# Will this change to a Trainium2 kernel pass its check?

The kernel runs 3 model parts in a row (ditxl, bertb, codegen350) on the 8 cores of one Trainium2 chip. It is written with Tile and Bass and kept as a source tree under src/, which a build step joins into one file. The check builds it, runs it in the instruction-level simulator with the race detector on, and compares the outputs with a reference. The source before the change passes.

## The change

~~~diff
--- a/src/common/attn.py
+++ b/src/common/attn.py
@@ -105,22 +105,22 @@
         maximum(k, a, 1, i)
         t_tile(k, a, 0, i)
         exp(k, a, 0, i)
+        if i == 0 and first:
+            first()
+        if i == 2 and second:
+            second()
         if i:
             pv(k, a, 0, i - 1)
-    if first:
-        first()
+    if third:
+        third()
     row(k, a, 1, 0)
     empty_row(k, a, 1, 0, k.dve)
     pv(k, a, 0, n - 1)
     row(k, a, 1, 1)
     empty_row(k, a, 1, 1, k.dve)
-    if second:
-        second()
     for i in range(n):
         t_tile(k, a, 1, i)
         exp(k, a, 1, i)
-        if i == 1 and third:
-            third()
         if i:
             pv(k, a, 1, i - 1)
         else:
--- a/src/ditxl/heads.py
+++ b/src/ditxl/heads.py
@@ -8,7 +8,7 @@
 def run(k):
     a, s, pe = heads(k), k.s, k.pe
     tile = lambda i: (attn.s_tile(k, a, 0, i), attn.maximum(k, a, 0, i))
-    b0, b1 = a.o_banks
+    bank = a.o_banks[1]
     qkv.tokens(k)
     columns.columns(k, 4)
     qkv.turn(k, 0)
@@ -28,5 +28,8 @@
     attn.row(k, a, 0, 0)
     attn.empty_row(k, a, 0, 0, k.act)
     pe.wait_ge(s.qv_act, 2)
-    attn.second_half(k, a, lambda: mod.second_sums(k, b1), lambda: mod.second_rest(k, b1), lambda: (columns.second_biases(k), mod.second_rows(k, b0)))
+    mod.second_sums(k, bank)
+    attn.second_half(
+        k, a, lambda: mod.second_rest(k, bank), lambda: (columns.second_biases(k), mod.second_rows(k, bank)),
+        lambda: pe.wait_ge(s.md_dve, 9))
 
--- a/src/ditxl/mod.py
+++ b/src/ditxl/mod.py
@@ -82,11 +82,11 @@
     rest(k, k.bank(bank), k.t.d_wm2b, c.M2, c.WM2 + 1, k.t.d_m2, 4)
 def second_rows(k, bank):
     t = k.t
-    k.pe.wait_ge(k.s.at_mix, 2)
     rows(k, k.bank(bank), c.M2, t.d_m2, t.d_m2r, 4, 7)
     exchange.gather(k, t.d_m2a[:], t.d_m2r[:], k.s.x_m2, "R b f -> S b R f")
 def second_total(k, bank):
     t, s, dve = k.t, k.s, k.dve
+    k.pe.wait_ge(s.at_mix, 2)
     total(k, bank, c.M2, t.d_m2a, s.x_m2, 7)
     b = t.d_cols
     dve.wait_ge(s.md_pe, 7)
~~~

## Review

The change moves the second modulation work earlier and puts its rows on the second o bank. What do the lines of src/common/attn.py show of s_tile, exp, row and empty_row, with the semaphores each waits for?

~~~text
$ cat -n src/common/attn.py | sed -n '1,80p'
1	from src.common.kernel import ACT, ALU, AX
2	class Heads:
3	    def __init__(self, n, e, aug, scale, slots, o_banks, qT, kT, vA, pT, nmax, rec, mix, base):
4	        self.n, self.e, self.aug, self.scale, self.slots, self.o_banks = n, e, aug, scale, slots, o_banks
5	        self.qT, self.kT, self.vA, self.pT, self.nmax, self.rec, self.mix = qT, kT, vA, pT, nmax, rec, mix
6	        self.b = base
7	def slot(k, a, r):
8	    return k.bank(a.slots[r % 3], 2 if a.n > 4 else 1)
9	def spans(a):
10	    return [(x, min(512, 128 * a.n - x)) for x in range(0, 128 * a.n, 512)]
11	def s_tile(k, a, h, i):
12	    s, pe, n, b = k.s, k.pe, a.n, a.b
13	    if h == 0 and i >= 3:
14	        pe.wait_ge(s.at_max, b["max"] + i - 2)
15	    elif h == 1 and i == 0:
16	        pe.wait_ge(s.at_max, b["max"] + n - 1)
17	    elif h == 1 and i == 1:
18	        pe.wait_ge(s.at_row, b["row"] + 1 + (n > 4))
19	    elif h == 1:
20	        pe.wait_ge(s.at_exp, b["exp"] + i - 1)
21	    r = i if h == 0 else n + 1 + 2 * i
22	    ps = slot(k, a, r)
23	    for x, w in spans(a):
24	        last = pe.matmul(ps[:, x : x + w], a.qT[h][:, 128 * i : 128 * i + 128], a.kT[h][:, x : x + w], start=True, stop=True)
25	    last.then_inc(s.at_pe, 1)
26	def maximum(k, a, h, i):
27	    s, dve, n = k.s, k.dve, a.n
28	    r = i if h == 0 else n + 1 + 2 * i
29	    dve.wait_ge(s.at_pe, a.b["pe"] + seen(a, r))
30	    dve.reduce_max(a.nmax[:, h * n + i : h * n + i + 1], slot(k, a, r)[:, : 128 * n], axis=AX.X, negate=True).then_inc(s.at_max, 1)
31	def parts(a):
32	    return (0, 4, a.n) if a.n > 4 else (0, 0, a.n)
33	def row(k, a, h, p):
34	    s, pe, n, b = k.s, k.pe, a.n, a.b
35	    r = n if h == 0 else 3 * n + 1
36	    first, last = parts(a)[p : p + 2]
37	    if p == 0 and h == 0:
38	        pe.wait_ge(s.at_max, b["max"] + n - 2)
39	    elif p == 0:
40	        pe.wait_ge(s.at_exp, b["exp"] + n - 1)
41	    if first == last:
42	        return
43	    pe.wait_ge(s.at_max, b["max"] + n * h + last)
44	    ps = slot(k, a, r)
45	    for i in range(first, last):
46	        mm = pe.matmul(ps[a.aug : a.aug + 1, 128 * i : 128 * i + 128], a.nmax[:, h * n + i : h * n + i + 1], k.t.ident[:], start=True, stop=True)
47	    mm.then_inc(s.at_pe, 1)
48	def empty_row(k, a, h, p, engine):
49	    n = a.n
50	    r = n if h == 0 else 3 * n + 1
51	    first, last = (128 * x for x in parts(a)[p : p + 2])
52	    if first == last:
53	        return
54	    engine.wait_ge(k.s.at_pe, a.b["pe"] + seen(a, r) - 1 + (p == 1))
55	    out, ps = a.qT[h][a.aug : a.aug + 1, first:last], slot(k, a, r)[a.aug : a.aug + 1, first:last]
56	    done = engine.copy(out, ps) if engine is k.act else engine.tensor_copy(out, ps)
57	    done.then_inc(k.s.at_row, 1)
58	def seen(a, r):
59	    more = a.n > 4
60	    return r + 1 + more * ((r >= a.n) + (r >= 3 * a.n + 1))
61	def t_tile(k, a, h, i):
62	    s, pe, n, b = k.s, k.pe, a.n, a.b
63	    if i == 0:
64	        pe.wait_ge(s.at_row, b["row"] + (h + 1) * (1 + (n > 4)))
65	    if h == 0:
66	        pe.wait_ge(s.at_max, b["max"] + n + i)
67	    elif i == 1:
68	        pe.wait_ge(s.at_exp, b["exp"] + n)
69	    elif i >= 3:
70	        pe.wait_ge(s.at_exp, b["exp"] + n + i - 2)
71	    r = n + 2 + 2 * i if h == 0 else 3 * n + 2 + i
72	    ps = slot(k, a, r)
73	    for x, w in spans(a):
74	        last = pe.matmul(ps[:, x : x + w], a.kT[h][:, 128 * i : 128 * i + 128], a.qT[h][:, x : x + w], start=True, stop=True)
75	    last.then_inc(s.at_pe, 1)
76	def exp(k, a, h, i):
77	    s, act, n = k.s, k.act, a.n
78	    r = n + 2 + 2 * i if h == 0 else 3 * n + 2 + i
79	    act.wait_ge(s.at_pe, a.b["pe"] + seen(a, r))
80	    act.activation(a.pT[:, h, i, :], slot(k, a, r)[:, : 128 * n], ACT.Exp, scale=a.scale).then_inc(s.at_exp, 1)
~~~

These lines show three slots reused in turn; exp waits on ACT for at_pe and increments at_exp. They do not show pv and second_half. What do the remaining lines show, and which wait guards the o banks?

~~~text
$ cat -n src/common/attn.py | sed -n '81,160p'
81	def pv(k, a, h, i):
82	    s, pe, n = k.s, k.pe, a.n
83	    pe.wait_ge(s.at_exp, a.b["exp"] + h * n + i + 1)
84	    w = a.e + 1
85	    o = k.bank(a.o_banks[h])
86	    for j in range(n):
87	        last = pe.matmul(o[:, w * j : w * j + w], a.pT[:, h, i, 128 * j : 128 * j + 128], a.vA[:, i, h, :w], start=i == 0 and j == 0, stop=i == n - 1, skip_group_check=True)
88	    if i == n - 1:
89	        last.then_inc(s.at_pv, 1)
90	def finish(k, a, h):
91	    s, dve, n, w = k.s, k.dve, a.n, a.e + 1
92	    o = k.bank(a.o_banks[h])[:, : n * w].rearrange("p (j w) -> p j w", w=w)
93	    dve.wait_ge(s.at_pv, a.b["pv"] + h + 1)
94	    if h == 1:
95	        dve.wait_ge(s.at_mix, a.b["mix"] + 2)
96	    dve.reciprocal(a.rec[:], o[:, :, a.e : a.e + 1]).then_inc(s.at_mix, 1)
97	    dve.wait_ge(s.at_mix, a.b["mix"] + 2 * h + 1)
98	    dve.tensor_mul(a.mix[:, :, a.e * h : a.e * h + a.e], o[:, :, : a.e], a.rec[:].to_broadcast([128, n, a.e])).then_inc(s.at_mix, 1)
99	def second_half(k, a, first=None, second=None, third=None):
100	    n = a.n
101	    row(k, a, 0, 1)
102	    empty_row(k, a, 0, 1, k.act)
103	    for i in range(n):
104	        s_tile(k, a, 1, i)
105	        maximum(k, a, 1, i)
106	        t_tile(k, a, 0, i)
107	        exp(k, a, 0, i)
108	        if i:
109	            pv(k, a, 0, i - 1)
110	    if first:
111	        first()
112	    row(k, a, 1, 0)
113	    empty_row(k, a, 1, 0, k.dve)
114	    pv(k, a, 0, n - 1)
115	    row(k, a, 1, 1)
116	    empty_row(k, a, 1, 1, k.dve)
117	    if second:
118	        second()
119	    for i in range(n):
120	        t_tile(k, a, 1, i)
121	        exp(k, a, 1, i)
122	        if i == 1 and third:
123	            third()
124	        if i:
125	            pv(k, a, 1, i - 1)
126	        else:
127	            finish(k, a, 0)
128	    pv(k, a, 1, n - 1)
129	    finish(k, a, 1)
~~~

The first lines of attn.py named slots and o_banks without numbers. Which banks does src/ditxl/heads.py give, and in what order does run queue its work?

~~~text
$ cat -n src/ditxl/heads.py | sed -n '1,60p'
1	from src.common import attn
2	from src.ditxl import config as c
3	from src.ditxl import columns, mod, qkv
4	def heads(k):
5	    t = k.t
6	    zero = dict(pe=0, max=0, row=0, exp=0, pv=0, mix=0)
7	    return attn.Heads(c.NT, c.E, c.AUG, c.SCALE, (0, 2, 6), (4, 5), (t.d_qT0, t.d_qT1), (t.d_kT0, t.d_kT1), t.d_vA, t.d_pT, t.d_nmax, t.d_rec, t.d_mix, zero)
8	def run(k):
9	    a, s, pe = heads(k), k.s, k.pe
10	    tile = lambda i: (attn.s_tile(k, a, 0, i), attn.maximum(k, a, 0, i))
11	    b0, b1 = a.o_banks
12	    qkv.tokens(k)
13	    columns.columns(k, 4)
14	    qkv.turn(k, 0)
15	    qkv.empty_turn(k, k.act, 0, 0), qkv.empty_turn(k, k.dve, 1, 0)
16	    qkv.turn(k, 1)
17	    qkv.empty_turn(k, k.act, 0, 1), qkv.empty_turn(k, k.act, 1, 1)
18	    pe.wait_ge(s.qt_dve, 1)
19	    tile(0)
20	    pe.wait_ge(s.qt_act, 2)
21	    tile(1)
22	    pe.wait_ge(s.qt_act, 3)
23	    tile(2)
24	    pe.wait_ge(s.co_dve, 1)
25	    qkv.v(k, 0)
26	    tile(3), tile(4), tile(5)
27	    qkv.v(k, 1)
28	    attn.row(k, a, 0, 0)
29	    attn.empty_row(k, a, 0, 0, k.act)
30	    pe.wait_ge(s.qv_act, 2)
31	    attn.second_half(k, a, lambda: mod.second_sums(k, b1), lambda: mod.second_rest(k, b1), lambda: (columns.second_biases(k), mod.second_rows(k, b0)))
~~~

The diff showed second_rows losing its wait on at_mix. What do second_sums, rows and total in src/ditxl/mod.py write, and what do they wait for?

~~~text
$ cat -n src/ditxl/mod.py | sed -n '1,80p'
1	from src.common import exchange
2	from src.common.kernel import ACT, ALU, BF
3	from src.common.setup import IDENT
4	from src.common.stream import RING
5	from src.ditxl import config as c
6	def cond(k, bank):
7	    t, s = k.t, k.s
8	    k.pe.wait_ge(s.su_pool, IDENT)
9	    k.pe.wait_ge(s.rows_m, 32)
10	    ps = k.bank(bank, dt=BF)[:, :2]
11	    k.pe.transpose(ps, t.d_cond[:], t.ident[:2, :2]).then_inc(s.md_pe, 1)
12	    k.dve.wait_ge(s.md_pe, 1)
13	    k.dve.tensor_copy(t.d_cc[:], ps).then_inc(s.md_dve, 1)
14	    k.act.wait_ge(s.md_dve, 1)
15	    k.act.activation(t.d_th[:], t.d_cc[:], ACT.Tanh, scale=0.5).then_inc(s.md_act, 1)
16	    k.dve.wait_ge(s.md_dve, 1)
17	    k.dve.tensor_scalar(t.d_half[:], t.d_cc[:], 0.5, None, ALU.mult).then_inc(s.md_dve, 1)
18	def silu(k):
19	    t, s = k.t, k.s
20	    k.dve.wait_ge(s.md_dve, 2)
21	    k.dve.wait_ge(s.md_act, 1)
22	    k.dve.scalar_tensor_tensor(t.d_silu[:], t.d_th[:], 1.0, t.d_half[:], ALU.add, ALU.mult).then_inc(s.md_dve, 1)
23	def sums(k, ps, w, blocks, load):
24	    t, s, pe = k.t, k.s, k.pe
25	    pe.wait_ge(k.ring[load % RING], 16 * (load // RING + 1))
26	    pe.wait_ge(s.md_dve, 3)
27	    for b in blocks:
28	        pe.matmul(ps[:, b : b + 1], w[:, 128 * b : 128 * b + 128], t.d_silu[:, 0:1], start=b == 0, stop=False, skip_group_check=True)
29	def rest(k, ps, w, n, load, mine, pe_at):
30	    t, s, pe, dve = k.t, k.s, k.pe, k.dve
31	    pe.wait_ge(k.ring[load % RING], 16 * (load // RING + 1))
32	    for b in range(n):
33	        last = pe.matmul(ps[:, b : b + 1], w[:, 128 * b : 128 * b + 128], t.d_silu[:16, 1:2], start=False, stop=True, skip_group_check=True)
34	    last.then_inc(s.md_pe, 1)
35	    dve.wait_ge(s.md_pe, pe_at + 1)
36	    dve.tensor_copy(mine[:], ps[:, :n]).then_inc(s.md_dve, 1)
37	def rows(k, ps, n, mine, out, pe_at, dve_at):
38	    t, s, pe, dve = k.t, k.s, k.pe, k.dve
39	    pe.wait_ge(s.md_dve, dve_at + 1)
40	    pe.wait_ge(s.su_pool, IDENT + 1)
41	    pe.matmul(ps[:n, :128], mine[:], t.ident_f[:], start=True, stop=True).then_inc(s.md_pe, 1)
42	    dve.wait_ge(s.md_pe, pe_at + 2)
43	    dve.tensor_copy(out[:], ps[:n, :128]).then_inc(s.md_dve, 1)
44	    k.pool.wait_ge(s.md_dve, dve_at + 2)
45	def total(k, bank, n, every, sem, dve_at):
46	    t, s, pe = k.t, k.s, k.pe
47	    pe.wait_ge(sem, exchange.RECV)
48	    pe.wait_ge(s.md_dve, dve_at + 2)
49	    for r in range(8):
50	        last = pe.matmul(k.bank(bank)[:, :n], every[:, r, :], t.ident_f[:n, :n], start=r == 0, stop=r == 7)
51	    last.then_inc(s.md_pe, 1)
52	def first(k, bank):
53	    t, ps = k.t, k.bank(bank)
54	    sums(k, ps, t.d_wm1, range(c.M1), c.WM1)
55	    rest(k, ps, t.d_wm1b, c.M1, c.WM1 + 1, t.d_m1, 1)
56	    rows(k, ps, c.M1, t.d_m1, t.d_m1r, 1, 3)
57	    exchange.gather(k, t.d_m1a[:], t.d_m1r[:], k.s.x_m1, "R b f -> S b R f")
58	def first_total(k, bank):
59	    total(k, bank, c.M1, k.t.d_m1a, k.s.x_m1, 3)
60	def first_columns(k, bank):
61	    t, s, dve = k.t, k.s, k.dve
62	    ps = k.bank(bank)
63	    dve.wait_ge(s.md_pe, 4)
64	    dve.wait_ge(s.b1_dve, 1)
65	    dve.tensor_add(t.d_sh1[:], ps[:, 0:9], t.d_b1[:, 0:9]).then_inc(s.md_dve, 1)
66	    dve.tensor_add(t.d_sc1[:], ps[:, 9:18], t.d_b1[:, 9:18]).then_inc(s.md_dve, 1)
67	def apply_first(k):
68	    t, s, dve, act = k.t, k.s, k.dve, k.act
69	    dve.wait_ge(s.md_dve, 7)
70	    dve.wait_ge(s.ln_ev, c.NT)
71	    act.wait_ge(s.md_dve, 7)
72	    act.wait_ge(s.ln_ev, c.NT)
73	    for j in range(c.KC):
74	        sc, sh = t.d_sc1[:, j : j + 1], t.d_sh1[:, j : j + 1]
75	        if j % 3 == 2:
76	            act.activation(t.d_hT[:, j, :], t.d_xT[:, j, :], ACT.Identity, bias=sh, scale=sc).then_inc(s.md_ha, 1)
77	        else:
78	            dve.tensor_scalar(t.d_hT[:, j, :], t.d_xT[:, j, :], sc, sh, ALU.mult, ALU.add).then_inc(s.md_h, 1)
79	def second_sums(k, bank):
80	    sums(k, k.bank(bank), k.t.d_wm2, range(c.M2), c.WM2)
~~~

heads.py gives slots (0, 2, 6) and o banks (4, 5); mod.py shows each rows with matmul, tensor_copy and a wait of pool ahead of the gather. Hazards to settle: bank 5 contents before second_sums and before pv of head 1; loads and tiles of the modulation used earlier; remote writes into d_m2a; counts of md_dve; engine order. What does the end of mod.py show?

~~~text
$ cat -n src/ditxl/mod.py | sed -n '79,125p'
79	def second_sums(k, bank):
80	    sums(k, k.bank(bank), k.t.d_wm2, range(c.M2), c.WM2)
81	def second_rest(k, bank):
82	    rest(k, k.bank(bank), k.t.d_wm2b, c.M2, c.WM2 + 1, k.t.d_m2, 4)
83	def second_rows(k, bank):
84	    t = k.t
85	    k.pe.wait_ge(k.s.at_mix, 2)
86	    rows(k, k.bank(bank), c.M2, t.d_m2, t.d_m2r, 4, 7)
87	    exchange.gather(k, t.d_m2a[:], t.d_m2r[:], k.s.x_m2, "R b f -> S b R f")
88	def second_total(k, bank):
89	    t, s, dve = k.t, k.s, k.dve
90	    total(k, bank, c.M2, t.d_m2a, s.x_m2, 7)
91	    b = t.d_cols
92	    dve.wait_ge(s.md_pe, 7)
93	    dve.wait_ge(s.co_dve, 3)
94	    dve.tensor_add(t.d_mod[:].rearrange("p m f -> p (m f)"), k.bank(bank)[:, : c.M2], t.d_bm[:]).then_inc(s.md_dve, 1)
95	    dve.wait_ge(s.md_dve, 10)
96	    dve.tensor_mul(t.d_mbo[:], t.d_mod[:, 0, :], b[:, c.B_O : c.B_O + 9]).then_inc(s.md_dve, 1)
97	    dve.tensor_mul(t.d_mbd[:], t.d_mod[:, 3, :], b[:, c.B_DOWN : c.B_DOWN + 9]).then_inc(s.md_dve, 1)
~~~

The q and k projections run ahead of the score tiles, and qkv.v is queued between them and after them. Which banks does src/ditxl/qkv.py fill, and on which engine are they emptied?

~~~text
$ cat -n src/ditxl/qkv.py | sed -n '1,80p'
1	from src.common.kernel import ACT, ALU
2	from src.common.stream import RING
3	from src.ditxl import config as c
4	TILE_BANK = (6, 7, 0, 1, 2, 3)
5	V_BANK = (4, 5)
6	TURN_BANK = ((6, 0), (2, 6))
7	def fixed(k):
8	    t, s, pool = k.t, k.s, k.pool
9	    todo = [(t.d_vA[:, :, :, c.E : c.E + 1], 1.0)] + [(v[64:128, :], 0.0) for v in (t.d_qT0, t.d_kT0, t.d_qT1, t.d_kT1)]
10	    todo += [(v[c.AUG : c.AUG + 1, :], 1.0) for v in (t.d_kT0, t.d_kT1)]
11	    pool.wait_ge(s.su_pool, 9)
12	    for i, (out, value) in enumerate(todo):
13	        pool.wait_ge(s.su_fix, i)
14	        pool.memset(out, value).then_inc(s.su_fix, 1)
15	FIXED = 7
16	def tokens(k):
17	    t, s, pe = k.t, k.s, k.pe
18	    pe.wait_ge(s.w_q, 16)
19	    pe.wait_ge(k.ring[c.WK % RING], 16 * (c.WK // RING + 1))
20	    for j in range(c.KC):
21	        pe.wait_ge((s.md_h, s.md_h, s.md_ha)[j % 3], (2 * (j // 3) + 1, 2 * (j // 3) + 2, j // 3 + 1)[j % 3])
22	        for n in range(c.NT):
23	            last = pe.matmul(k.bank(TILE_BANK[n])[:, :288], t.d_hT[:, j, 128 * n : 128 * n + 128], t.d_wqkv[:, 0:2, j, :], start=j == 0, stop=j == c.KC - 1)
24	            if j == c.KC - 1:
25	                last.then_inc(s.qk_pe, 1)
26	    for n in range(c.NT):
27	        engine, done = ((k.act, s.qk_act), (k.dve, s.qk_dve))[n % 2]
28	        engine.wait_ge(s.qk_pe, n + 1)
29	        src = k.bank(TILE_BANK[n])[:, :288]
30	        (engine.copy(t.d_qk[:, n, :], src) if engine is k.act else engine.tensor_copy(t.d_qk[:, n, :], src)).then_inc(done, 1)
31	def v(k, u):
32	    t, s, pe, act = k.t, k.s, k.pe, k.act
33	    if u == 0:
34	        pe.wait_ge(s.w_v, 16)
35	    ps = k.bank(V_BANK[u])
36	    for i in range(3):
37	        for j in range(c.KC):
38	            n = 128 * (3 * u + i)
39	            last = pe.matmul(ps[:, 144 * i : 144 * i + 144], t.d_hT[:, j, n : n + 128], t.d_wqkv[:, 2, j, :], start=j == 0, stop=j == c.KC - 1)
40	    last.then_inc(s.qv_pe, 1)
41	    act.wait_ge(s.qv_pe, u + 1)
42	    act.copy(t.d_vA[:, 3 * u : 3 * u + 3, :, : c.E], ps[:, :432].rearrange("p (i h e) -> p i h e", i=3, h=2)).then_inc(s.qv_act, 1)
43	def turn(k, h):
44	    t, s, pe = k.t, k.s, k.pe
45	    pe.wait_ge(s.qk_act, 3)
46	    pe.wait_ge(s.qk_dve, 3)
47	    for i in range(2):
48	        if (h, i) == (1, 1):
49	            pe.wait_ge(s.qt_act, 1)
50	        ps = k.bank(TURN_BANK[h][i], 2)
51	        for n in range(c.NT):
52	            at = 144 * i + c.E * h
53	            last = pe.matmul(ps[: c.E, 128 * n : 128 * n + 128], t.d_qk[:, n, at : at + c.E], t.ident[:], start=True, stop=True)
54	        last.then_inc(s.qt_pe, 1)
55	def empty_turn(k, engine, i, h):
56	    t, s = k.t, k.s
57	    out = ((t.d_qT0, t.d_qT1), (t.d_kT0, t.d_kT1))[i][h][: c.E, :]
58	    at = (c.B_Q, c.B_K)[i] + h
59	    ps, bias = k.bank(TURN_BANK[h][i], 2)[: c.E, : c.T], t.d_cols[: c.E, at : at + 1]
60	    engine.wait_ge(s.co_dve, 1)
61	    engine.wait_ge(s.su_fix, FIXED)
62	    engine.wait_ge(s.qt_pe, 2 * h + i + 1)
63	    if engine is k.act:
64	        engine.activation(out, ps, ACT.Identity, bias=bias).then_inc(s.qt_act, 1)
65	    else:
66	        engine.tensor_scalar(out, ps, bias, None, ALU.add).then_inc(s.qt_dve, 1)
~~~

qkv.v accumulates into banks 4 and 5 and act.copy empties each with qv_act, which heads.py awaits at 2 before second_half. So that side of bank 5 is ordered. The diff alters the moment of the gather into d_m2a and of its neighbours. Where in src/ are the d_m2 and d_wm2 tiles and the exchange calls defined and used?

~~~text
$ grep -rnE 'd_m2|d_wm2|d_b2|x_m2|exchange\.|second_|d_rows|d_cols\b' src
src/ditxl/down.py:15:            dve.wait_ge(s.sent_ff, 3 * exchange.SENT)
src/ditxl/down.py:31:            exchange.scatter(k, (t.d_pr0, t.d_pr1)[u][:, :, f, :], t.d_part[:, :, f, :], getattr(s, f"x_ff_{u}{p}"), "R p S m l -> S p R m l", s.sent_ff)
src/ditxl/down.py:39:    pe.wait_ge(getattr(s, f"x_ff_{u}{p}"), exchange.RECV)
src/ditxl/plan.py:9:        ("d_rows", [ROWS, 128], BF, "load", "ln1"), ("d_cols", [128, ROWS], F32, "ln1", "cattn"), ("d_bm", [128, M2], F32, "ln1", "attn"),
src/ditxl/plan.py:10:        ("d_rows1", [M1, 128], BF, "load", "ln1"), ("d_b1", [128, M1], F32, "ln1", "ln1"), ("d_cond", [2, 128], BF, "load", "ln1"), ("d_cc", [128, 2], F32, "ln1", "ln1"),
src/ditxl/plan.py:14:        ("d_m2", [128, M2], F32, "qkv", "attn"), ("d_m2r", [M2, 128], F32, "qkv", "attn"),
src/ditxl/plan.py:24:    w, _ = run(xt[0][3], ("d_wm2", [128, 128 * M2], BF, "qkv", "attn"), ("d_wm2b", [16, 128 * M2], BF, "qkv", "attn"))
src/ditxl/plan.py:41:    blocks, _ = run(mid, ("d_m1a", [M1, 8, 128], F32, "load", "ln1"), ("d_m2a", [M2, 8, 128], F32, "load", "attn"))
src/ditxl/columns.py:8:    k.pe.transpose(ps, t.d_rows1[:], t.ident[: c.M1, : c.M1]).then_inc(s.b1_pe, 1)
src/ditxl/columns.py:16:    k.pe.transpose(ps, t.d_rows[:], t.ident[: c.ROWS, : c.ROWS]).then_inc(s.co_pe, 1)
src/ditxl/columns.py:18:    k.dve.tensor_copy(t.d_cols[:], ps).then_inc(s.co_dve, 1)
src/ditxl/columns.py:19:def second_biases(k):
src/ditxl/columns.py:22:    k.dve.tensor_copy(t.d_bm[:], t.d_cols[:, 0:36]).then_inc(s.co_dve, 1)
src/ditxl/columns.py:24:    k.dve.tensor_scalar(t.d_bm[:, 18:27], t.d_cols[:, 18:27], 1.0, None, ALU.add).then_inc(s.co_dve, 1)
src/ditxl/mod.py:47:    pe.wait_ge(sem, exchange.RECV)
src/ditxl/mod.py:57:    exchange.gather(k, t.d_m1a[:], t.d_m1r[:], k.s.x_m1, "R b f -> S b R f")
src/ditxl/mod.py:79:def second_sums(k, bank):
src/ditxl/mod.py:80:    sums(k, k.bank(bank), k.t.d_wm2, range(c.M2), c.WM2)
src/ditxl/mod.py:81:def second_rest(k, bank):
src/ditxl/mod.py:82:    rest(k, k.bank(bank), k.t.d_wm2b, c.M2, c.WM2 + 1, k.t.d_m2, 4)
src/ditxl/mod.py:83:def second_rows(k, bank):
src/ditxl/mod.py:86:    rows(k, k.bank(bank), c.M2, t.d_m2, t.d_m2r, 4, 7)
src/ditxl/mod.py:87:    exchange.gather(k, t.d_m2a[:], t.d_m2r[:], k.s.x_m2, "R b f -> S b R f")
src/ditxl/mod.py:88:def second_total(k, bank):
src/ditxl/mod.py:90:    total(k, bank, c.M2, t.d_m2a, s.x_m2, 7)
src/ditxl/mod.py:91:    b = t.d_cols
src/ditxl/up.py:10:    pe.wait_ge(getattr(s, f"x_h2_0{p}"), exchange.RECV)
src/ditxl/up.py:22:    act.activation(t.d_hid[:n, m, :], k.bank(bank)[:n, :384], ACT.Gelu_apprx_tanh, bias=t.d_cols[:n, c.B_UP + m : c.B_UP + m + 1]).then_inc(s.up_act, 1)
src/ditxl/up.py:27:            pe.wait_ge(getattr(s, f"x_h2_1{p}"), exchange.RECV)
src/ditxl/load.py:8:    act.dma_start(t.d_rows1[:], g("b_mod")[0 : 2 * c.D].rearrange("(n p) -> n p", p=128)).then_inc(k.s.rows_1, 16)
src/ditxl/load.py:20:    r = t.d_rows
src/ditxl/load.py:47:    issue(k, c.WM2, [(t.d_wm2[:], wm[0:128, one:]), (t.d_wm2b[:], wm[128:144, one:])])
src/ditxl/qkv.py:59:    ps, bias = k.bank(TURN_BANK[h][i], 2)[: c.E, : c.T], t.d_cols[: c.E, at : at + 1]
src/ditxl/heads.py:31:    attn.second_half(k, a, lambda: mod.second_sums(k, b1), lambda: mod.second_rest(k, b1), lambda: (columns.second_biases(k), mod.second_rows(k, b0)))
src/ditxl/out.py:16:    exchange.to_rank0(k, lambda r: k.y0[u][c.L * r : c.L * (r + 1), :], t.d_out[:, u, :], *((s.x_y0_0, s.sent0, s.own0), (s.x_y0_1, s.sent2, s.own2))[u])
src/ditxl/oproj.py:14:        exchange.scatter(k, t.d_mr[:, u], t.d_mix[64 * h : 64 * h + 64], (s.x_mix0, s.x_mix1)[u], "R (S a) j f -> S (a j) R f")
src/ditxl/oproj.py:19:    pe.wait_ge((s.x_mix0, s.x_mix1)[u], exchange.RECV)
src/ditxl/oproj.py:26:    dve.tensor_tensor(t.d_mT[:, u], ps, t.d_cols[:, c.B_V : c.B_V + 9].unsqueeze(2).to_broadcast([128, c.KC, c.L]), ALU.add).then_inc(s.op_dve, 1)
src/ditxl/oproj.py:58:            k.pool.wait_ge(s.sent_h2, exchange.SENT * p)
src/ditxl/oproj.py:60:        exchange.gather(k, (t.d_h2a0, t.d_h2a1)[u][:, :, f, :], t.d_h2[:, u, f, :], getattr(s, f"x_h2_{u}{p}"), "R p k l -> S p R k l", sent=s.sent_h2)
(63 lines in all)
~~~

second_rows lets the pool gather earlier. Where does src/ditxl/plan.py place d_m2a, d_wm2, d_m2, d_m2r and d_bm, and who lies beside them?

~~~text
$ cat -n src/ditxl/plan.py | sed -n '1,53p'
1	from concourse import mybir
2	from src.common.arena import run
3	from src.ditxl.config import D, E, KC, L, M1, M2, NT, ROWS, T
4	BF, F32 = mybir.dt.bfloat16, mybir.dt.float32
5	def columns(at):
6	    col = [128, KC]
7	    return run(
8	        at,
9	        ("d_rows", [ROWS, 128], BF, "load", "ln1"), ("d_cols", [128, ROWS], F32, "ln1", "cattn"), ("d_bm", [128, M2], F32, "ln1", "attn"),
10	        ("d_rows1", [M1, 128], BF, "load", "ln1"), ("d_b1", [128, M1], F32, "ln1", "ln1"), ("d_cond", [2, 128], BF, "load", "ln1"), ("d_cc", [128, 2], F32, "ln1", "ln1"),
11	        ("d_th", [128, 2], F32, "ln1", "ln1"), ("d_half", [128, 2], F32, "ln1", "ln1"), ("d_silu", [128, 2], BF, "ln1", "attn"),
12	        ("d_m1", [128, M1], F32, "ln1", "ln1"), ("d_m1r", [M1, 128], F32, "ln1", "ln1"),
13	        ("d_sh1", col, F32, "ln1", "qkv"), ("d_sc1", col, F32, "ln1", "qkv"),
14	        ("d_m2", [128, M2], F32, "qkv", "attn"), ("d_m2r", [M2, 128], F32, "qkv", "attn"),
15	        ("d_mod", [128, 4, KC], F32, "attn", "cattn"), ("d_mbo", col, F32, "attn", "oproj"), ("d_mbd", col, F32, "attn", "cattn"),
16	        ("d_st", [128, NT, 3, 6], F32, "ln1", "ln1"), ("d_mv", [128, NT, 2], F32, "ln1", "ln1"), ("d_rs", [128, NT], F32, "ln1", "ln1"),
17	        ("d_nmax", [128, 2 * NT], BF, "attn", "attn"), ("d_rec", [128, NT, 1], F32, "attn", "attn"),
18	    )
19	def early(at):
20	    x, at = run(at, ("d_x", [128, NT, D], BF, "load", "ln1"), ("d_xh", [128, 3, D], BF, "ln1", "ln1"))
21	    p, _ = run(x[0][3], ("d_pT", [128, 2, NT, T], BF, "attn", "attn"))
22	    qk, _ = run(x[0][3], ("d_qk", [128, NT, 288], BF, "qkv", "qkv"))
23	    xt, at = run(at, ("d_xT", [128, KC, T], BF, "ln1", "ln1"), ("d_wm1", [128, 128 * M1], BF, "load", "ln1"), ("d_wm1b", [16, 128 * M1], BF, "load", "ln1"))
24	    w, _ = run(xt[0][3], ("d_wm2", [128, 128 * M2], BF, "qkv", "attn"), ("d_wm2b", [16, 128 * M2], BF, "qkv", "attn"))
25	    rest, at = run(
26	        at,
27	        ("d_hT", [128, KC, T], BF, "ln1", "qkv"), ("d_wqkv", [128, 3, KC, 144], BF, "load", "qkv"),
28	        *((f"d_{n}T{h}", [128, T], BF, "load", "attn") for n in "qk" for h in range(2)), ("d_vA", [128, NT, 2, E + 1], BF, "load", "attn"),
29	    )
30	    return x + p + qk + xt + w + rest, at
31	def middle(at):
32	    return run(at, ("d_wo", [128, KC, D], BF, "load", "oproj"), ("d_wup", [128, KC, 576], BF, "load", "boproj"), ("d_wdn", [128, 5, D], BF, "load", "cqkv"))
33	def rows(at):
34	    ch, f = [128, 2, KC, L], "oproj"
35	    first, mid = run(
36	        at,
37	        ("d_mix", [128, NT, 144], BF, "attn", "attn"), ("d_mr", [L, 2, 8, 144], BF, "load", f), ("d_xo", [2 * L, D], BF, "load", f),
38	        ("d_xb", ch, F32, "attn", f), ("d_mT", ch, BF, f, f), ("d_rb", ch, BF, f, f), ("d_c", ch, BF, f, f),
39	        ("d_sq", ch, BF, f, f), ("d_rstd", [128, 2, L], F32, f, f), ("d_t", ch, BF, f, f),
40	    )
41	    blocks, _ = run(mid, ("d_m1a", [M1, 8, 128], F32, "load", "ln1"), ("d_m2a", [M2, 8, 128], F32, "load", "attn"))
42	    last, end = run(
43	        mid,
44	        ("d_h2", ch, BF, f, "upn"), ("d_out", [L, 2, D], BF, "upn", "cattn"), ("d_r", ch, F32, f, "cattn"), ("d_y", ch, BF, "dnc", "cattn"),
45	    )
46	    return first + blocks + last, end
47	def ff(at):
48	    every = [128, 8, KC, L]
49	    return run(
50	        at,
51	        ("d_h2a0", every, BF, "oproj", "upn"), ("d_pr0", every, BF, "oproj", "upn"), ("d_h2a1", every, BF, "oproj", "boproj"),
52	        ("d_hid", [128, 5, 384], BF, "upc", "cqkv"), ("d_part", every, BF, "dnc", "cattn"), ("d_pr1", every, BF, "oproj", "cattn"),
53	    )
~~~

Each entry of plan.py names a first and a last phase. In which order does src/schedule.py queue the kernels, above all around heads.run of ditxl and second_total?

~~~text
$ cat -n src/schedule.py | sed -n '1,80p'
1	from concourse import mybir
2	from src.bertb import ff, qkv as bqkv
3	from src.bertb import heads as bheads
4	from src.bertb import oproj as boproj
5	from src.bertb import out as bout
6	from src.codegen350 import ff as cff
7	from src.codegen350 import keys, rot, scores
8	from src.codegen350 import qkv as cqkv
9	from src import stream_order as stream
10	from src.codegen350.load import COUNTS
11	from src.plan import FIRST, LOADED, SCORES, SECOND, SUM
12	from src.common import exchange, setup
13	from src.common.warm import warm
14	from src.ditxl import columns, down, heads, ln1, load, mod, oproj, out, own, qkv, up
15	BF, ACT = mybir.dt.bfloat16, mybir.ActivationFunctionType
16	def first_vectors(k):
17	    mod.silu(k)
18	    load.short_rows(k)
19	    columns.first_biases(k, 6)
20	    mod.first(k, 7)
21	    load.late_rows(k)
22	def start(k):
23	    k.act.preload_act_table_set("exp_and_others")
24	    setup.constants(k)
25	    load.early(k)
26	    qkv.fixed(k)
27	    mod.cond(k, 7)
28	    k.act.preload_act_table_set("natural_log_exp_and_others")
29	    ln1.ln1(k, lambda: first_vectors(k), lambda: mod.first_total(k, 7))
30	    mod.first_columns(k, 7)
31	    mod.apply_first(k)
32	def ditxl(k):
33	    heads.run(k)
34	    oproj.send_mix(k)
35	    mod.second_total(k, 4)
36	    own.own_rows(k, 4)
37	    bqkv.columns(k, 4)
38	    warm(k, 6, 4)
39	    oproj.project(k, 0), oproj.ln2_start(k, 0), oproj.ln2_end(k, 0), oproj.send_h2(k, 0)
40	    oproj.project(k, 1)
41	    up.up(k, 0)
42	    oproj.ln2_start(k, 1)
43	    up.up(k, 1)
44	    oproj.ln2_end(k, 1), oproj.send_h2(k, 1)
45	    k.act.preload_act_table(ACT.Gelu_apprx_tanh)
46	    up.up(k, 2)
47	    bqkv.fixed(k)
48	    down.residual(k, 0)
49	    down.down(k, 0, 0, 6)
50	    down.down(k, 0, 6, 9)
51	    down.total(k, 0, 0), bqkv.hand_over(k, 0)
52	    down.total(k, 0, 1), bqkv.hand_over(k, 1)
53	    for m in range(2):
54	        up.late(k, m, m + 1), up.gelu(k, 1, m, m + 1)
55	    k.act.preload_act_table_set("natural_log_exp_and_others")
56	def bertb(k):
57	    bqkv.products(k), bqkv.empty(k)
58	    bheads.run(k, lambda: (down.total(k, 0, 2), boproj.residual(k)))
59	    boproj.send_mix(k, 8)
60	    up.late(k, 2, 3)
61	    k.pe.wait_ge(k.s.up_act, 6)
62	    up.late(k, 3, 1)
63	    k.pe.wait_ge(k.s.at_mix, 8)
64	    keys.turns(k, 0, (0, 4, 5))
65	    keys.turned(k, k.pe, 3)
66	    boproj.project(k)
67	    k.pe.wait_ge(k.s.up_act, 7)
68	    up.late(k, 4, 2, 0, 4)
69	    boproj.ln_start(k)
70	    up.late(k, 4, 2, 4)
71	    boproj.ln_end(k)
72	    warm(k, 0, 6)
73	    rot.ranks(k), rot.masks(k)
74	    k.act.preload_act_table(ACT.Gelu_apprx_tanh)
75	    up.gelu(k, 1, 2, 3), up.gelu(k, 1, 3, 1), up.gelu(k, 1, 4, 2)
76	    ff.up(k), ff.residual(k)
77	    k.act.preload_act_table_set("natural_log_exp_and_others")
78	    k.pe.wait_ge(k.s.up_act, 10)
79	    down.down(k, 1, 0, 1)
80	    k.pe.wait_ge(k.s.bu_act, 2)
~~~

The sums wait for the ring load WM2. Behind which waits does src/ditxl/load.py issue that load?

~~~text
$ cat -n src/ditxl/load.py | sed -n '1,48p'
1	from src.common.stream import RING, issue, issue_by_rank
2	from src.ditxl import config as c
3	def early(k):
4	    t, act, g = k.t, k.act, lambda n: k.ins["ditxl_" + n]
5	    act.wait_ge(k.s.su_pool, 1)
6	    act.dma_start(t.d_cond[0:1, :], g("cond")[:, 0:128]).then_inc(k.s.rows_m, 16)
7	    act.dma_start(t.d_cond[1:2, :16], g("cond")[:, 128:144]).then_inc(k.s.rows_m, 16)
8	    act.dma_start(t.d_rows1[:], g("b_mod")[0 : 2 * c.D].rearrange("(n p) -> n p", p=128)).then_inc(k.s.rows_1, 16)
9	def short_rows(k):
10	    t, g, x = k.t, lambda n: k.ins["ditxl_" + n].rearrange("(k p) n -> p k n", p=128), c.X[3]
11	    k.act.wait_ge(k.ring[x % RING], 16 * (x // RING + 1))
12	    k.act.dma_start(t.d_wqkv[:, 0], g("w_q")).then_inc(k.s.w_q, 16)
13	def late_rows(k):
14	    g = k.ins["ditxl_w_v"].rearrange("(k p) n -> p k n", p=128)
15	    k.pool.wait_ge(k.s.x_m1, 16)
16	    k.pool.dma_start(k.t.d_wqkv[:, 2], g).then_inc(k.s.w_v, 16)
17	def rows(k):
18	    t, sp, g = k.t, k.sp, lambda n: k.ins["ditxl_" + n]
19	    sp.wait_ge(k.s.su_pool, 2)
20	    r = t.d_rows
21	    whole = lambda at, v, n: sp.dma_start(r[at : at + n, :], v.rearrange("(n p) -> n p", p=128)).then_inc(k.s.rows_d, 16)
22	    for i, n in ((c.B_Q, "q"), (c.B_K, "k")):
23	        sp.dma_start(r[i : i + 2, : c.E], g("b_" + n).rearrange("(h e) -> h e", e=c.E)).then_inc(k.s.rows_d, 16)
24	    whole(c.B_MOD, g("b_mod")[2 * c.D :], 36)
25	    whole(c.B_V, g("b_v"), 9)
26	    whole(c.B_O, g("b_o"), 9)
27	    whole(c.B_DOWN, g("b_down"), 9)
28	    whole(c.B_UP, g("b_up")[0:512], 4)
29	    sp.dma_start(r[c.B_UP + 4 : c.B_UP + 5, :64], g("b_up")[512:576].rearrange("(n p) -> n p", p=64)).then_inc(k.s.rows_d, 16)
30	ROW_DMAS = 8
31	def first(k):
32	    t, g = k.t, lambda n: k.ins["ditxl_" + n]
33	    x, wm, one = g("x").rearrange("(p j) d -> p j d", j=c.NT), g("w_mod"), 128 * c.M1
34	    tile = lambda j: (t.d_x[:, j, :], x[:, j, :])
35	    issue(k, c.X[0], [tile(0), tile(1), (t.d_wm1[:], wm[0:128, :one]), (t.d_wm1b[:], wm[128:144, :one]), tile(2), tile(3), tile(4), tile(5)])
36	    k.sp.wait_ge(k.s.x_m1, 16)
37	    issue(k, c.WK, [(t.d_wqkv[:, 1], g("w_k").rearrange("(k p) n -> p k n", p=128))])
38	def second(k):
39	    t, g = k.t, lambda n: k.ins["ditxl_" + n]
40	    kp = lambda w: w.rearrange("(k p) n -> p k n", p=128)
41	    wm, one, wo, wdn = g("w_mod"), 128 * c.M1, kp(g("w_o")), g("w_down")
42	    xr = g("x").rearrange("(h r l) d -> r h l d", h=2, r=8)
43	    issue(k, c.WO, [(t.d_wo[:, :5, :], wo[:, :5, :]), (t.d_wo[:, 5:, :], wo[:, 5:, :])])
44	    issue(k, c.WUP, [(t.d_wup[:], kp(g("w_up"))), (t.d_wdn[:, :4, :], kp(wdn[0:512, :])), (t.d_wdn[:64, 4, :], wdn[512:576, :])])
45	    k.sp.wait_ge(k.s.md_h, 6)
46	    k.sp.wait_ge(k.s.md_ha, 3)
47	    issue(k, c.WM2, [(t.d_wm2[:], wm[0:128, one:]), (t.d_wm2b[:], wm[128:144, one:])])
48	    issue_by_rank(k, c.XO, 2, lambda r: [(t.d_xo[c.L * h : c.L * (h + 1), :], xr[r, h]) for h in range(2)])
~~~

second_total uses bank 4 and now carries at_mix 2; xT memory of d_wm2 is guarded by md_h 6 and md_ha 3. attn.second_half is shared code and schedule.py line 58 gives bertb a callback. Which positions does src/bertb/heads.py use?

~~~text
$ cat -n src/bertb/heads.py | sed -n '1,19p'
1	from src.common import attn
2	from src.bertb import config as c
3	from src.bertb import qkv
4	from src.ditxl.config import NT as N
5	BASE = dict(pe=4 * N + 4, max=2 * N, row=4, exp=2 * N, pv=2, mix=4)
6	O_BANKS = (6, 7)
7	def run(k, between):
8	    t, s, pe = k.t, k.s, k.pe
9	    a = attn.Heads(c.NT, c.E, c.AUG, c.SCALE, qkv.BANKS, O_BANKS, (t.b_qT0, t.b_qT1), (t.b_kT0, t.b_kT1), t.b_vA, t.b_pT, t.b_nmax, t.b_rec, t.b_mix, BASE)
10	    pe.wait_ge(s.bq_act, 2)
11	    pe.wait_ge(s.bq_dve, 2)
12	    for i in range(c.NT):
13	        if i == 2:
14	            qkv.turn_v(k)
15	            pe.wait_ge(s.bq_act, 4)
16	        attn.s_tile(k, a, 0, i), attn.maximum(k, a, 0, i)
17	    between()
18	    attn.row(k, a, 0, 0)
19	    attn.second_half(k, a)
~~~

bertb calls second_half without callbacks, and down.total runs before it; so its order is untouched. plan.py keeps d_m2a from load to attn and d_wm2 from qkv to attn. Bank 5 now holds rows with start=True on 36 partitions before pv. rest ends with stop=True before rows, and mod.first already puts sums, rest and rows on one bank, 7. Does the check agree that the waits hold?

## Verdict

1. The change moves second_sums, second_rest and second_rows earlier, puts rows on bank 5 instead of 4 and moves the at_mix 2 wait to second_total.
2. Bank 5: qkv.v's contents are read by act.copy, and heads.py line 30 awaits qv_act 2 before the sums. Slots are banks 0 to 3, 6 and 7, and head 0's pv uses 4. rows waits md_dve 8, after the rest copy. md_dve 9, after the rows copy, now precedes head 1's pv.
3. Bank 4: total in second_total waits at_mix 2, which finish(0) signals after its last read.
4. Cycle: at i=0 PE issues rest after t_tile(0,0), while DVE waits md_pe 5 after maximum(1,0). At i=2 rows waits md_dve 8 and DVE waits md_pe 6 after maximum(1,2). The PE waits before those points need earlier maxima, rows and exp, besides qv_act 2, md_dve 3, su_pool and the WM2 loads. PE needs md_dve 9 before row(1,0), and DVE does not need that row first. No cycle.
5. Loads: WM2 waits md_h 6 and md_ha 3 in load.py, independent of attention.
6. Memory: d_m2a is reserved from load to attn and d_m2, d_m2r and d_bm have their own bytes. Pool has no other work queued between the gather and send_mix.
7. bertb/heads.py line 19 passes no callbacks, so it is unchanged.
8. PSUM flags: start=True begins rows, head 1's pv and total afresh; mod.first uses the same bank pattern. The heaviest risk, bank 5, is ordered, so the kernel likely passes.

Forecast: passes.

## The check

~~~text
tile_stack_ditxl_bertb_codegen350.py: 43 modules, 1852 lines
Relative error of output 0 in the simulator: 2.491e-03
Relative error of output 1 in the simulator: 5.698e-03
Relative error of output 2 in the simulator: 7.306e-03
1 passed
~~~

## What the pass rests on

The changed kernel passed, as the waits read before suggested. The moved wait now stands in second_total, and total writes bank 4, from which finish(0) reads. The md_dve 9 wait is the other candidate, but row(1,0) also waits for a later maximum there. Does the run without at_mix 2 show a race on bank 4?

The wait of PE for at_mix 2 in second_total orders the total matmuls into bank 4 after finish(0), whose DVE reciprocal and tensor_mul read head 0's output there. Without it PE still waits for x_m2 and md_dve 9, both reached from the rows copy that stands before finish(0) on DVE, while head 1's exp waits on ACT for PE and its pv waits on PE for ACT. Nothing read then orders total after those two reads, so the race detector should report a PSUM conflict between PE and DVE.

~~~diff
--- a/src/ditxl/mod.py
+++ b/src/ditxl/mod.py
@@ -86,7 +86,7 @@
     exchange.gather(k, t.d_m2a[:], t.d_m2r[:], k.s.x_m2, "R b f -> S b R f")
 def second_total(k, bank):
     t, s, dve = k.t, k.s, k.dve
-    k.pe.wait_ge(s.at_mix, 2)
+    pass
     total(k, bank, c.M2, t.d_m2a, s.x_m2, 7)
     b = t.d_cols
     dve.wait_ge(s.md_pe, 7)
~~~

Bank conflict: the race detector should stop the run with a PsumBankConflict between the total matmul of mod.py writing bank 4 on PE and the DVE tensor_mul in finish of head 0.

~~~text
tile_stack_ditxl_bertb_codegen350.py: 43 modules, 1852 lines
E   concourse.bass_interp.WorkerRaceCondition: Worker process crashed during simulation: 4 (exit code 1), 8 (exit code 1)
E   Worker 4 raised bass_rust.PsumBankConflict: PSUM bank conflict (core 3): PE WRITE(banks) and the earlier DVE READ(banks) both use PSUM bank 4, partitions 0-31, and nothing orders them: the earlier instruction is DVE instruction #70 and engine PE is only synchronized with DVE instructions through #68. Two engines may not access one 2048-byte PSUM bank within the same 32-partition quadrant at the same time, reads included and whether or not their bytes overlap (here partitions 0-127 on DVE and 0-127 on PE): the bank is one single-ported RAM per partition and the hardware does not arbitrate. On trn2 the NEFF runs to completion and NRT reports TRAINIUM_NC_ERROR_TYPE_PSUM_COLLISION (NRT_EXEC_COMPLETED_WITH_ERR, code 1004), a colliding read can return corrupted data and a colliding Activation or DVE write is mostly dropped; measured for every pairing of a PE write, an Activation read or write and a DVE read or write in one block, clean across quadrants and across banks. Order the two with a semaphore wait, or put them on different banks. (neuron-cc's scheduler fences such pairs, in a p
E   Prior Instruction I-2250 : DVE TensorTensor wait:S[at_mix]>=1 out=[dt.bfloat16@timed_kernel/d_mix_180_set:[[864, 128], [144, 6], [1, 72]]] in=[dt.float32@banks_set+2048:[[4096, 128], [73, 6], [1, 72]], dt.float32@timed_kernel/d_rec_122_set:[[6, 128], [1, 6], [0, 72]]] op=AluOpType.mult  update:S[at_mix]++1 layer=timed_kernel
E   Current Instruction I-2327 :  PE Matmult wait:S[md_dve]>=9 out=[dt.float32@banks_set+2048:[[4096, 128], [1, 36]]] in=[dt.float32@timed_kernel/ident_f_96_set:[[128, 36], [1, 36]], dt.float32@timed_kernel/d_m2a_191_set:[[1024, 36], [1, 128]]] start_tensor_calc=True stop_tensor_calc=False tile_size=(64, 128) tile_position=(0, 0)  layer=timed_kernel
E   Prior READ AP: PhysicalAccessPattern(ap=[[4096, 128], [73, 6], [1, 72]], offset=2048, dtype=dt.float32, dynamic_ap_info=None, memref='banks', memsetref='banks_set', shape_register=None, bass_ap=None)
E   Current WRITE AP: PhysicalAccessPattern(ap=[[4096, 128], [1, 36]], offset=2048, dtype=dt.float32, dynamic_ap_info=None, memref='banks', memsetref='banks_set', shape_register=None, bass_ap=None)
E   Prior Instruction Traceback:
E     File "test_sim_stack_ditxl_bertb_codegen350.py", line 1161, in test_tile_stack_ditxl_bertb_codegen350
E       _rtest()
E     File "test_sim_stack_ditxl_bertb_codegen350.py", line 867, in test_tile_stack_ditxl_bertb_codegen350
E       _ret = tile_stack_ditxl_bertb_codegen350_kernel(tc, ins, outs)
E     File "src/main.py:27, in tile_stack_ditxl_bertb_codegen350_kernel
E       schedule__program(k)
E     File "src/schedule.py:152, in schedule__program
E       schedule__ditxl(k)
E     File "src/schedule.py:33, in schedule__ditxl
E       ditxl_heads__run(k)
E     File "src/ditxl/heads.py:32, in ditxl_heads__run
E       common_attn__second_half(
E     File "src/common/attn.py:127, in common_attn__second_half
E       common_attn__finish(k, a, 0)
E     File "src/common/attn.py:98, in common_attn__finish
E       dve.tensor_mul(a.mix[:, :, a.e * h : a.e * h + a.e], o[:, :, : a.e], a.rec[:].to_broadcast([128, n, a.e])).then_inc(s.at_mix, 1)
E   Current Instruction Traceback:
E     File "test_sim_stack_ditxl_bertb_codegen350.py", line 1161, in test_tile_stack_ditxl_bertb_codegen350
E       _rtest()
E     File "test_sim_stack_ditxl_bertb_codegen350.py", line 867, in test_tile_stack_ditxl_bertb_codegen350
E       _ret = tile_stack_ditxl_bertb_codegen350_kernel(tc, ins, outs)
E     File "src/main.py:27, in tile_stack_ditxl_bertb_codegen350_kernel
E       schedule__program(k)
E     File "src/schedule.py:152, in schedule__program
E       schedule__ditxl(k)
E     File "src/schedule.py:35, in schedule__ditxl
E       ditxl_mod__second_total(k, 4)
E     File "src/ditxl/mod.py:90, in ditxl_mod__second_total
E       ditxl_mod__total(k, bank, ditxl_config__M2, t.d_m2a, s.x_m2, 7)
E     File "src/ditxl/mod.py:50, in ditxl_mod__total
E       last = pe.matmul(k.bank(bank)[:, :n], every[:, r, :], t.ident_f[:n, :n], start=r == 0, stop=r == 7)
E   (The other workers' errors are in this exception's `raised`, and on stderr.)
1 failed
~~~

## Why

The change moves the rows matmul of second_rows in src/ditxl/mod.py from bank 4 to bank 5, and PE now waits for at_mix 2 in second_total, before total writes bank 4. The tensor_mul of finish(0) in src/common/attn.py signals that count after reading bank 4. With the wait taken away, the run ended in a PsumBankConflict on bank 4 between that tensor_mul, DVE instruction #70, and a matmul of total, with PE synchronized with DVE only through #68. No run took away the md_dve 9 wait before head 1's pv on bank 5, so its part is not isolated. In the source before the change and in the version that passed, PE waited for at_mix 2 before its first modulation matmul into bank 4 after finish(0); the changed kernel without that wait failed.

Read before the verdict: src/common/attn.py:1-80, src/common/attn.py:81-160, src/ditxl/heads.py:1-60, src/ditxl/mod.py:1-80, src/ditxl/mod.py:79-125, src/ditxl/qkv.py:1-80, src/ditxl/plan.py:1-53, src/schedule.py:1-80, src/ditxl/load.py:1-48, src/bertb/heads.py:1-19.
